# Will this change to a Trainium2 kernel pass its check?

The kernel runs 3 model parts in a row (unet, mamba780, pythia1b) on the 8 cores of one Trainium2 chip. It is written with Tile and Bass and kept as a source tree under src/, which a build step joins into one file. The check builds it, runs it in the instruction-level simulator with the race detector on, and compares the outputs with a reference. The source before the change passes.

## The change

~~~diff
--- a/src/common/exchange.py
+++ b/src/common/exchange.py
@@ -47,6 +47,24 @@
         r = arm.logical % CORES
         if r:
             k.pool.wait_ge(k.sem("p2p"), calls * len(engines(r)))
+            k.pool.wait_ge(k.sem("mn.sqa"), 5)
+        else:
+            k.pool.nop()
+DBG = [("un.q1", 1), ("un.k1", 1), ("un.q2", 1), ("un.k2", 1), ("un.nm", 2), ("un.res", 2), ("un.ln", 2)]
+def probe(k, name):
+    for arm in k.pool.switch_core_id(n=128):
+        r = arm.logical % CORES
+        if r == 0:
+            k.pool.nop()
+            continue
+        peer = get_cc_xor_peer_info(arm.logical, r)
+        mask = 1 << engines(r)[0]
+        k.pool.remote_sem_update(k.sem(DBG[r - 1][0]), k.sem("mn.sqa"), peer.peer_pid, peer.peer_routing_id, mask)
+def probe_wait(k, name):
+    for arm in k.pool.switch_core_id(n=128):
+        if arm.logical % CORES == 0:
+            for r in range(1, CORES):
+                k.pool.wait_ge(k.sem(DBG[r - 1][0]), DBG[r - 1][1] + (1 if name == "D" else 2))
         else:
             k.pool.nop()
 
--- a/src/pythia/output.py
+++ b/src/pythia/output.py
@@ -1,4 +1,4 @@
-from src.common.exchange import deal, to_all
+from src.common.exchange import deal, probe, probe_wait, to_all
 from src.common.kernel import ALU, AXIS
 from src.common.stream import RING, TURN, ring
 from src.common.turn import columns, turn
@@ -30,8 +30,11 @@
     s, v, p, dv = k.sb, k.dve, k.pool, k.sem("po.dv")
     v.wait_ge(k.sem("po.pe"), 1)
     v.tensor_copy(s["po"][:].rearrange("p c t -> p (c t)"), bank[:, 0 : TOK * CHUNKS]).then_inc(dv, 1)
+    p.wait_ge(ring(k, L_DN1), TURN * (L_DN1 // RING + 1))
+    probe(k, "D")
     p.wait_ge(dv, 3)
     deal(k, s["rv"][:], s["po"][:].rearrange("p c t -> p (c t)"), "R p (S f) -> S p R f", k.sem("po.r"), k.sem("mg.l"))
+    probe_wait(k, "D")
 def reduce_dve(k):
     s, v, dv = k.sb, k.dve, k.sem("po.dv")
     v.wait_ge(k.sem("po.r"), 16)
~~~

## Review

The change adds a probe that sends remote semaphore updates from Pool in src/common/exchange.py and waits for them after deal in src/pythia/output.py. What do the existing helpers in src/common/exchange.py do, and what surrounds the edited spot?

~~~text
$ cat -n src/common/exchange.py | sed -n '1,80p'
1	from concourse.replica_groups import get_cc_xor_peer_info
2	from src.common.kernel import CORES
3	PIECES = 64
4	def to_all(k, dst, src, pattern, arrived, local, **sizes):
5	    return k.pool.remote_dma_broadcast_einops(dst, src, remote_sem=arrived, local_sem=local, repeat=pattern, sizes=sizes or None)
6	def deal(k, dst, src, pattern, arrived, local):
7	    return k.pool.remote_dma_broadcast_einops(dst, src, remote_sem=arrived, local_sem=local, rearrange=pattern)
8	def arrival(k, n, piece):
9	    return k.sem(f"ag{n % 2}{piece}")
10	def gather160(k, n, buf, wide, fold, cut, sem, value):
11	    width = wide.shape[1]
12	    js = width // 128
13	    local = k.sem("agl")
14	    def straight(piece, a, b):
15	        to_all(k, buf[:, 0:8, a:b], wide[:, a:b], "R p t -> S p R t", arrival(k, n, piece), local)
16	    k.pool.wait_ge(sem, value - 1)
17	    straight("A", 0, cut)
18	    k.pool.wait_ge(sem, value)
19	    for h in range(2):
20	        to_all(k, buf[:, 8 + h, 0:width], fold[h : 32 * js : 2, :], "R (j c) t -> S (R c) (j t)", arrival(k, n, "F"), local, j=js)
21	    straight("B", cut, width)
22	def engines(rank):
23	    mask = get_cc_xor_peer_info(rank, rank).peer_dma_mask
24	    return [e for e in range(16) if mask >> e & 1]
25	GAIN = sum(len(engines(r)) for r in range(1, CORES))
26	def to_rank0(k, moves, sem):
27	    for arm in k.pool.switch_core_id(n=128):
28	        r = arm.logical % CORES
29	        if r == 0:
30	            k.pool.nop()
31	            continue
32	        peer = get_cc_xor_peer_info(arm.logical, r)
33	        assert peer.peer_dma_mask == sum(1 << e for e in engines(r))
34	        todo = moves(r)
35	        for i, (dst, src) in enumerate(todo):
36	            mask = sum(1 << e for e in engines(r)[i :: len(todo)])
37	            k.pool.remote_dma(dst, src, k.sem(sem), k.sem("p2p"), peer.peer_pid, peer.peer_routing_id, mask)
38	def on_rank0_wait(k, sem, value, ready):
39	    for arm in k.pool.switch_core_id(n=128):
40	        if arm.logical % CORES == 0:
41	            k.pool.wait_ge(k.sem(sem), value)
42	        else:
43	            k.pool.nop()
44	    k.pool.nop().then_inc(k.sem(ready), 1)
45	def sends_done(k, calls):
46	    for arm in k.pool.switch_core_id(n=128):
47	        r = arm.logical % CORES
48	        if r:
49	            k.pool.wait_ge(k.sem("p2p"), calls * len(engines(r)))
50	        else:
51	            k.pool.nop()
~~~

The file shows to_rank0 sending from every non-zero rank, and sends_done waiting on p2p where the change adds a wait for mn.sqa at 5. src/pythia/output.py now calls the probe once, while the new wait thresholds also allow other names. What do the edited function and its neighbours in src/pythia/output.py do?

~~~text
$ cat -n src/pythia/output.py | sed -n '1,80p'
1	from src.common.exchange import deal, to_all
2	from src.common.kernel import ALU, AXIS
3	from src.common.stream import RING, TURN, ring
4	from src.common.turn import columns, turn
5	from src.pythia.config import B_DOWN, B_O, CHUNKS, HEAD, TOK, UP
6	from src.pythia.plan import L_DN0, L_DN1, L_PO
7	def begin(k):
8	    k.dve.tensor_scalar(k.sb["eye8"][:], k.sb["eye"][:], 0.125, None, ALU.mult).then_inc(k.sem("po.dv"), 1)
9	    b = k.sb["pcol"]
10	    k.dve.tensor_tensor(b[:, B_O : B_O + 2], b[:, B_O : B_O + 2], b[:, B_DOWN : B_DOWN + 2], ALU.add).then_inc(k.sem("po.dv"), 1)
11	def partial(k, bank):
12	    s, pe = k.sb, k.pe
13	    pe.wait_ge(k.sem("po.dv"), 1)
14	    pe.wait_ge(k.sem("pn.ac"), 1)
15	    pe.matmul(bank[:, 0 : TOK * CHUNKS], s["eye8"][:], s["xT"][:].rearrange("p c t -> p (c t)"), start=True, stop=False, skip_group_check=True)
16	    pe.wait_ge(ring(k, L_PO), TURN * (L_PO // RING + 1))
17	    pe.wait_ge(k.sem("pa.dv"), 11)
18	    for o in range(CHUNKS):
19	        for m in range(2):
20	            pe.matmul(bank[:, TOK * o : TOK * o + TOK], s["pwo"][:, m, 128 * o : 128 * o + 128], s["mixT"][:, m], start=False, stop=False, skip_group_check=True)
21	    for load in (L_DN0, L_DN1):
22	        pe.wait_ge(ring(k, load), TURN * (load // RING + 1))
23	    pe.wait_ge(k.sem("pf.ac"), 1)
24	    for o in range(CHUNKS):
25	        for j in range(UP):
26	            mm = pe.matmul(bank[:, TOK * o : TOK * o + TOK], s["wdown"][:, j, 128 * o : 128 * o + 128], s["hid"][:, j], start=False,
27	                           stop=(j == UP - 1), skip_group_check=True)
28	    mm.then_inc(k.sem("po.pe"), 1)
29	def send(k, bank):
30	    s, v, p, dv = k.sb, k.dve, k.pool, k.sem("po.dv")
31	    v.wait_ge(k.sem("po.pe"), 1)
32	    v.tensor_copy(s["po"][:].rearrange("p c t -> p (c t)"), bank[:, 0 : TOK * CHUNKS]).then_inc(dv, 1)
33	    p.wait_ge(dv, 3)
34	    deal(k, s["rv"][:], s["po"][:].rearrange("p c t -> p (c t)"), "R p (S f) -> S p R f", k.sem("po.r"), k.sem("mg.l"))
35	def reduce_dve(k):
36	    s, v, dv = k.sb, k.dve, k.sem("po.dv")
37	    v.wait_ge(k.sem("po.r"), 16)
38	    v.tensor_reduce(s["ysl"][:].rearrange("p m t -> p (m t)"), s["rv"][:].rearrange("p r f -> p f r"), AXIS.X, ALU.add).then_inc(dv, 1)
39	    v.wait_ge(dv, 4)
40	    bias = s["pcol"][:, B_O : B_O + 2].unsqueeze(2).to_broadcast([128, 2, TOK])
41	    v.tensor_tensor(s["ysl"][:], s["ysl"][:], bias, ALU.add).then_inc(dv, 1)
42	def rows(k, bank):
43	    s, pe, v, p, dv = k.sb, k.pe, k.dve, k.pool, k.sem("po.dv")
44	    pe.wait_ge(dv, 5)
45	    turn(k, [(dst, s["ysl"][:, m]) for m, dst in enumerate(columns(bank[0:TOK], 2))]).then_inc(k.sem("po.pe"), 1)
46	    v.wait_ge(k.sem("po.pe"), 2)
47	    v.tensor_copy(s["y2s"][:], bank[0:TOK, 0:HEAD]).then_inc(dv, 1)
48	    p.wait_ge(dv, 6)
49	    to_all(k, s["y2row"][:], s["y2s"][:], "R p c -> S p (R c)", k.sem("po.y"), k.sem("mg.l"))
~~~

Which lines of src name mn.sqa or one of the seven semaphores un.q1, un.k1, un.q2, un.k2, un.nm, un.res and un.ln that the probe now increments?

~~~text
$ grep -rnE 'mn\.sqa|sqa|un\.|"un|\.q1|\.k1|\.nm|\.res|\.ln' src
src/mamba/proj.py:11:    k.pe.wait_ge(k.sem("un.y"), 4)
src/mamba/norm.py:6:SPLIT = (("mn.sqd", range(0, 6)), ("mn.sqa", range(6, 10)))
src/mamba/norm.py:15:        k.act.activation(sq[:, ch], y[:, ch], ACT.Square).then_inc(k.sem("mn.sqa"), 1)
src/mamba/rows.py:9:    p.wait_ge(k.sem("un.y"), 4)
src/schedule.py:52:    k.pe.wait_ge(k.sem("un.h"), 8)
src/schedule.py:89:    rows.residual(k)
src/schedule.py:125:    m_output.residual_rows(k, b[4], b[6])
src/schedule.py:132:    m_output.residual_turn(k, b[0])
src/schedule.py:185:    on_rank0_wait(k, "un.rows", GAIN, "y0.ok")
src/schedule.py:214:    with arena.section(k, "unet"):
src/unet/config.py:9:SHARD = {"unet_x": (None, EIGHT), "unet_w_c1": (None, None, EIGHT), "unet_w_c2": (None, None, EIGHT)}
src/unet/config.py:10:SHARD |= {f"unet_w_{x}": (None, PAIRS) for x in "qkv"} | {f"unet_b_{x}": (PAIRS,) for x in "qkv"}
src/unet/config.py:11:SHARD |= {"unet_w_o": (None, EIGHT)} | {f"unet_{x}": (EIGHT,) for x in VECTORS if x != "time"} | {"unet_time": (None, EIGHT)}
src/unet/output.py:7:    v, s, o, y, g, w, vec = k.dve, k.sb, k.sem("un.o"), k.sem("un.y"), k.sb["gB"], k.sb["wo"], k.sb["vec"]
src/unet/output.py:17:    pe, v, s, o, y = k.pe, k.dve, k.sb, k.sem("un.o"), k.sem("un.y")
src/unet/output.py:27:    k.sp.wait_ge(k.sem("un.y"), 4)
src/unet/output.py:28:    k.sp.dma_start(out=rows_view(dram)[:, :, 0:MINE], in_=k.sb["xt"][:]).then_inc(k.sem("un.own"), 16)
src/unet/output.py:30:    k.pool.wait_ge(k.sem("un.y"), 4)
src/unet/output.py:31:    to_rank0(k, lambda r: [(rows_view(dram)[:, :, MINE * r : MINE * r + MINE], k.sb["xt"][:])], "un.rows")
src/unet/plan.py:63:    return [_rows(k.sb[f"wc{c}"][:, :, j], k.ins[f"unet_w_c{c}"][j]) for j in js]
src/unet/plan.py:65:    dst, src, odd = k.sb[f"w{x}"], k.ins[f"unet_w_{x}"], k.rank(k.sp) % 2
src/unet/plan.py:68:    dst, src, odd = k.sb["wv"], k.ins["unet_w_v"], k.rank(k.act) % 2
src/unet/plan.py:71:    src, wo = k.ins["unet_w_o"], k.sb["wo"]
src/unet/conv.py:9:    pe, cv = k.pe, k.sem("un.cv")
src/unet/conv.py:34:    s, a, h = k.sb, k.act, k.sem("un.h")
src/unet/conv.py:42:    gather160(k, n, k.sb[buf], k.sb["h0"][:], k.sb["h1"], CUT, k.sem("un.h"), 2 * n + 2)
src/unet/conv.py:60:    vec, v, cv = k.sb["vec"], k.dve, k.sem("un.cv")
src/unet/conv.py:72:    s, vec, v, cv, dv = k.sb, k.sb["vec"], k.dve, k.sem("un.cv"), k.sem("un.res")
src/unet/conv.py:73:    v.wait_ge(k.sem("un.h"), 2)
src/unet/attention.py:12:        pe.wait_ge(k.sem("un.qa"), 1)
src/unet/attention.py:13:        pe.wait_ge(k.sem("un.qd"), 1)
src/unet/attention.py:15:        pe.wait_ge(k.sem("un.qa"), 2)
src/unet/attention.py:16:        pe.wait_ge(k.sem("un.qd"), 2)
src/unet/attention.py:18:        pe.wait_ge(k.sem("un.mx"), 2 * t - 2)
src/unet/attention.py:20:        pe.wait_ge(k.sem("un.ex"), 1)
src/unet/attention.py:22:    pe.matmul(hi[:], q[64:128, at : at + 128], key[64:128, :]).then_inc(k.sem("un.sc"), 1)
src/unet/attention.py:25:    v.wait_ge(k.sem("un.sc"), t + 1)
src/unet/attention.py:28:        v.tensor_reduce(k.sb["negm"][:, head, col : col + 1], k.ps[bank][:], AXIS.X, ALU.max, negate=True).then_inc(k.sem("un.mx"), 1)
src/unet/attention.py:35:    k.pe.wait_ge(k.sem("un.mx"), value)
src/unet/attention.py:38:    mm.then_inc(k.sem("un.st"), 1)
(84 lines in all)
~~~

Line 15 of src/mamba/norm.py increments mn.sqa per channel from the activation engine, and un.res is used in src/unet/conv.py line 72; the listing was cut. What is the order of calls in lines 1 to 80 of src/schedule.py?

~~~text
$ cat -n src/schedule.py | sed -n '1,80p'
1	from concourse import mybir
2	from src.common import arena, stream
3	from src.common.exchange import GAIN, PIECES, arrival, on_rank0_wait, sends_done
4	from src.common.kernel import BF
5	from src.common.warm import warm
6	from src.common.tables import EXP, GELU, SILU, SQRT, load_table
7	from src.mamba import conv as m_conv, decay, gate, norm, output as m_output, plan as mamba, prep, proj, rows, ssd
8	from src.pythia import attention as p_attention, ffn, norm as p_norm, output as p_output, plan as pythia, prep as p_prep, qkv as p_qkv
9	from src.unet import attention, conv, load, output, plan as unet
10	from src.unet.config import TAPS
11	def after_gather(k, n):
12	    k.sp.wait_ge(arrival(k, n, "B"), 16 * (n // 2 + 1))
13	def unet_layer(k):
14	    load.dmas(k)
15	    stream.issue(k, unet.L_C1, unet.taps(k, 1, TAPS[:2]))
16	    q, key = unet.query_key(k, "q"), unet.query_key(k, "k")
17	    load.turn(k)
18	    prep.columns_begin(k)
19	    rows.squares_begin(k)
20	    prep.masks(k)
21	    conv.block1(k)
22	    load.late_dmas(k)
23	    k.act.wait_ge(arrival(k, 0, "B"), 16)
24	    prep.dmas(k)
25	    warm(k, 22, k.ps[7])
26	    conv.convolve1(k)
27	    after_gather(k, 0)
28	    stream.issue(k, unet.L_C2, unet.taps(k, 2, TAPS) + q[:1])
29	    conv.block2(k)
30	    after_gather(k, 1)
31	    stream.issue(k, unet.L_K, key[:1] + q[1:] + key[1:])
32	    k.act.wait_ge(arrival(k, 1, "B"), 16)
33	    stream.issue_by(k.act, k.sem("w.v"), unet.value(k))
34	    stream.issue_by(k.act, k.sem("w.o"), unet.out(k))
35	    warm(k, 20, k.ps[0])
36	    conv.convolve2(k)
37	    k.pool.wait_ge(arrival(k, 1, "B"), 16)
38	    stream.issue_by(k.pool, k.sem("w.qkv"), pythia.attention(k, "q"))
39	    conv.block3(k)
40	    after_gather(k, 2)
41	    stream.issue(k, mamba.L_U, mamba.loads(k))
42	    stream.issue(k, pythia.L_KP, pythia.early(k))
43	    stream.issue(k, mamba.L_O, mamba.output_loads(k))
44	    k.pool.wait_ge(arrival(k, 2, "B"), 32)
45	    stream.issue_by(k.pool, k.sem("w.dt"), mamba.dt_loads(k))
46	    prep.columns(k, k.ps[7])
47	    prep.diagonals(k)
48	    warm(k, 18, k.ps[5])
49	    attention.run(k, p_prep.dmas)
50	    conv.send(k, 3, "gB")
51	    prep.gains(k)
52	    k.pe.wait_ge(k.sem("un.h"), 8)
53	    warm(k, 14, k.ps[5])
54	    output.project(k)
55	    p_prep.columns(k, k.ps[5])
56	    p_prep.keys(k, (k.ps[0], k.ps[1]), k.ps[7])
57	def mamba_stream(k, y0):
58	    after_gather(k, 4)
59	    stream.issue(k, pythia.L_VP, pythia.values(k) + pythia.up(k, 0) + pythia.up(k, 1))
60	    output.own_rows(k, y0)
61	    k.sp.wait_ge(k.sem("mj.pe"), 8)
62	    stream.issue(k, pythia.L_DN0, pythia.down(k, 0))
63	def mamba_layer(k, y0):
64	    b = k.ps
65	    k.pe.wait_ge(k.sem("pk.ac"), 6)
66	    output.turn_rows(k)
67	    norm.squares(k)
68	    proj.first(k, (b[3], b[1], b[2]))
69	    proj.dt(k, b[0])
70	    norm.sums(k, b[7])
71	    proj.channels(k, b[4], 128)
72	    decay.steps(k, b[0])
73	    proj.channels(k, b[5], 256)
74	    decay.cumulate(k, b[0])
75	    decay.fades(k, 0, b[7])
76	    norm.spread(k, b[6])
77	    m_conv.pad(k)
78	    decay.fades(k, 1, b[0])
79	    for x in (2, 0, 1, 3, 4):
80	        m_conv.scale(k, x)
~~~

The earlier grep was cut at 40 of 84 lines. Which lines name the exact seven probe semaphores or mn.sqa, with quotes around the name?

~~~text
$ grep -rnE '"(un\.(q1|k1|q2|k2|nm|res|ln)|mn\.sqa)"|f"un\.|f"mn\.' src
src/mamba/norm.py:6:SPLIT = (("mn.sqd", range(0, 6)), ("mn.sqa", range(6, 10)))
src/mamba/norm.py:15:        k.act.activation(sq[:, ch], y[:, ch], ACT.Square).then_inc(k.sem("mn.sqa"), 1)
src/unet/conv.py:72:    s, vec, v, cv, dv = k.sb, k.sb["vec"], k.dve, k.sem("un.cv"), k.sem("un.res")
src/unet/attention.py:98:    ln = k.sem("un.ln")
src/unet/attention.py:102:    a.activation(s[rec][:], s[rec][:], ACT.Exp, scale=-1.0).then_inc(k.sem("un.nm"), 1)
src/unet/attention.py:103:    v.wait_ge(k.sem("un.nm"), 1 + i)
src/unet/qkv.py:12:        for bank, name, done in ((0, "wq", "un.q1"), (1, "wk", "un.k1"))])
src/unet/qkv.py:20:    mm.then_inc(k.sem("un.q2"), 1)
src/unet/qkv.py:27:    mm.then_inc(k.sem("un.k2"), 1)
src/unet/qkv.py:37:    a.wait_ge(k.sem("un.q1"), 1)
src/unet/qkv.py:40:    a.wait_ge(k.sem("un.k2"), 1)
src/unet/qkv.py:42:    v.wait_ge(k.sem("un.k1"), 1)
src/unet/qkv.py:44:    v.wait_ge(k.sem("un.q2"), 1)
~~~

The grep showed mn.sqa incremented at line 15 of src/mamba/norm.py. Who waits for mn.sqa, and with what value, in that file?

~~~text
$ cat -n src/mamba/norm.py | sed -n '1,50p'
1	from src.common.exchange import arrival
2	from src.common.kernel import ACT, ALU
3	from src.common.roots import by_pool
4	from src.mamba.config import CH, CHUNKS, EPS
5	GATHER = 4
6	SPLIT = (("mn.sqd", range(0, 6)), ("mn.sqa", range(6, 10)))
7	def squares(k):
8	    y, sq = k.sb["yT"], k.sb["sq"]
9	    for eng in (k.dve, k.act):
10	        for piece, value in (("A", 48), ("F", 96), ("B", 48)):
11	            eng.wait_ge(arrival(k, GATHER, piece), value)
12	    for ch in SPLIT[0][1]:
13	        k.dve.tensor_tensor(sq[:, ch], y[:, ch], y[:, ch], ALU.mult).then_inc(k.sem("mn.sqd"), 1)
14	    for ch in SPLIT[1][1]:
15	        k.act.activation(sq[:, ch], y[:, ch], ACT.Square).then_inc(k.sem("mn.sqa"), 1)
16	def sums(k, bank):
17	    s, pe, v, tp, dv = k.sb, k.pe, k.dve, k.sem("mn.pe"), k.sem("mn.dv")
18	    for name, chunks in SPLIT:
19	        pe.wait_ge(k.sem(name), len(chunks))
20	    for i in range(3):
21	        for ch in range(CHUNKS):
22	            mm = pe.matmul(bank[:, i : i + 1], s["sq"][:, ch, 128 * i : 128 * i + 128], s["wcol"][:, ch : ch + 1], start=(ch == 0), stop=(ch == 9))
23	    mm.then_inc(tp, 1)
24	    v.wait_ge(tp, 1)
25	    v.tensor_scalar(s["rst"][:], bank[:, 0:3], 1.0 / CH, EPS, ALU.mult, ALU.add).then_inc(dv, 1)
26	    k.pool.wait_ge(dv, 1)
27	    by_pool(k, s["rst"][:]).then_inc(k.sem("mn.pool"), 1)
28	def spread(k, bank):
29	    s, pe, tp = k.sb, k.pe, k.sem("mn.pe")
30	    pe.wait_ge(k.sem("mn.pool"), 1)
31	    for i in range(3):
32	        mm = pe.matmul(bank[:, 128 * i : 128 * i + 128], s["rst"][:, i : i + 1].to_broadcast([128, 128]), s["eye"][:])
33	    mm.then_inc(tp, 1)
34	    k.dve.wait_ge(tp, 2)
35	    k.dve.tensor_copy(s["Rb"][:], bank[:, 0:384]).then_inc(k.sem("mn.dv"), 1)
~~~

PE waits for mn.sqa at line 19 of src/mamba/norm.py with 4. No definition of remote_sem_update was seen in src. Where does the library define or describe remote_sem_update?

~~~text
$ grep -rnE remote_sem_update lib/concourse
(library or docs, not printed)
~~~

The grep named the sems un.q1, un.k1, un.q2 and un.k2 in src/unet/qkv.py. How many times is each incremented in all, and which engine waits for each?

~~~text
$ cat -n src/unet/qkv.py | sed -n '1,60p'
1	from src.common.kernel import ACT, ALU
2	from src.common.project import pieces, whole
3	from src.common.stream import loaded
4	from src.unet.config import CHUNKS, CUT
5	from src.unet.plan import L_K, L_KS, L_Q, L_QS
6	def query_key(k):
7	    g = k.sb["gA"]
8	    k.pe.wait_ge(*loaded(k, L_Q))
9	    k.pe.wait_ge(*loaded(k, L_K))
10	    pieces(k, 2, 32, CUT, 512, [
11	        (k.ps[bank], lambda ch, w=k.sb[name]: w[:, ch, 0:128], lambda ch, a, b: g[:, ch, a:b], k.sem(done))
12	        for bank, name, done in ((0, "wq", "un.q1"), (1, "wk", "un.k1"))])
13	def shared_query(k):
14	    k.pe.wait_ge(*loaded(k, L_QS))
15	    for ch in range(CHUNKS):
16	        for half in range(2):
17	            at = 256 * half
18	            mm = k.pe.matmul(k.ps[3][64 * half : 64 * half + 64, 0:256], k.sb["wq"][:, ch, 128:192], k.sb["gA"][:, ch, at : at + 256],
19	                             start=(ch == 0), stop=(ch == 9), tile_position=(0, 64 * half))
20	    mm.then_inc(k.sem("un.q2"), 1)
21	def shared_key(k):
22	    k.pe.wait_ge(*loaded(k, L_KS))
23	    for ch in range(CHUNKS):
24	        for half in (0, 64):
25	            mm = k.pe.matmul(k.ps[2][half : half + 64, :], k.sb["wk"][:, ch, 128:192], k.sb["gA"][:, ch],
26	                             start=(ch == 0), stop=(ch == 9), tile_position=(0, half))
27	    mm.then_inc(k.sem("un.k2"), 1)
28	def value(k, blocks):
29	    g, w = k.sb["gA"], k.sb["wv"]
30	    k.pe.wait_ge(k.sem("w.v"), 16 * 6)
31	    for t in blocks:
32	        at = 160 * (t % 3)
33	        whole(k, k.ps[4 + t // 3][:, at : at + 160], lambda ch: g[:, ch, 128 * t : 128 * t + 128], lambda ch: w[:, ch, :], k.sem("un.v"))
34	def evacuate(k, act_gap):
35	    s, a, v, qa, qd = k.sb, k.act, k.dve, k.sem("un.qa"), k.sem("un.qd")
36	    a.wait_ge(k.sem("in.dv"), 9)
37	    a.wait_ge(k.sem("un.q1"), 1)
38	    a.activation(s["q0"][:], k.ps[0][:], ACT.Identity, bias=s["bcol"][:, 0:1], scale=0.125).then_inc(qa, 1)
39	    act_gap(k)
40	    a.wait_ge(k.sem("un.k2"), 1)
41	    a.activation(s["ks"][:], k.ps[2][:], ACT.Identity, bias=s["bcol"][:, 3:4]).then_inc(qa, 1)
42	    v.wait_ge(k.sem("un.k1"), 1)
43	    v.tensor_scalar(s["k0"][:], k.ps[1][:], s["bcol"][:, 2:3], None, ALU.add).then_inc(qd, 1)
44	    v.wait_ge(k.sem("un.q2"), 1)
45	    v.tensor_scalar(s["qs"][:], k.ps[3][:, 0:256], 0.125, s["bcol"][:, 1:2], ALU.mult, ALU.add).then_inc(qd, 1)
46	def evacuate_value(k):
47	    s, v = k.sb, k.dve
48	    v.wait_ge(k.sem("un.v"), 3)
49	    bias = s["bvb"][:].unsqueeze(1).to_broadcast([128, 3, 160])
50	    v.tensor_tensor(s["v0"][:, 0:3], k.ps[4][:, 0:480].rearrange("p (t c) -> p t c", t=3), bias, ALU.add)
51	    v.wait_ge(k.sem("un.v"), 4)
52	    v.tensor_tensor(s["v0"][:, 3], k.ps[5][:, 0:160], s["bvb"][:], ALU.add).then_inc(k.sem("un.qd"), 1)
~~~

The grep named un.ln at line 98 and un.nm at line 102 of src/unet/attention.py. How many increments does each receive in all, and what waits for them?

~~~text
$ cat -n src/unet/attention.py | sed -n '50,129p'
50	        pe.wait_ge(k.sem("un.qd"), 3)
51	    else:
52	        pe.wait_ge(ex, 2 * rt - 1)
53	    r = slice(128 * rt, 128 * rt + 128)
54	    for i, b in enumerate(TURNED[rt % 2]):
55	        mm = scores_t(k, k.ps[b], slice(0, 512), 64 * i, s["k0"][:, r], s["q0"][:], s["mrow"][:])
56	    mm.then_inc(k.sem("un.st"), 1)
57	    if rt == 3:
58	        a.wait_ge(k.sem("un.st"), 5)
59	        a.copy(s["mrowc"][:], k.ps[6][:, 0:256]).then_inc(ex, 1)
60	    a.wait_ge(k.sem("un.st"), 2 + rt if rt < 3 else 6)
61	    for i, b in enumerate(TURNED[rt % 2]):
62	        a.activation(s["pt"][:, i, rt], k.ps[b][:], ACT.Exp).then_inc(ex, 1)
63	def shared(k, pair):
64	    pe, a, s, ex = k.pe, k.act, k.sb, k.sem("un.ex")
65	    pe.wait_ge(ex, 8 if pair == 0 else 10)
66	    for rt in range(2):
67	        for half in range(2):
68	            r = slice(256 * pair + 128 * rt, 256 * pair + 128 * rt + 128)
69	            bank, cols = k.ps[TURNED[pair][half]], slice(256 * rt, 256 * rt + 256)
70	            mm = scores_t(k, bank, cols, 64 * half, s["ks"][:, r], s["qs"][:], s["mrowc"][:])
71	    mm.then_inc(k.sem("un.st"), 1)
72	    a.wait_ge(k.sem("un.st"), 7 + pair)
73	    for half in range(2):
74	        src = k.ps[TURNED[pair][half]][:].rearrange("p (r t) -> p r t", r=2)
75	        a.activation(s["ptc"][:, 2 * pair : 2 * pair + 2, 256 * half : 256 * half + 256], src, ACT.Exp).then_inc(ex, 1)
76	def mix_own(k, rt):
77	    k.pe.wait_ge(k.sem("un.ex"), 2 * rt + 3 if rt < 3 else 10)
78	    if rt == 0:
79	        k.pe.wait_ge(k.sem("un.mx"), 12)
80	    for bank in (0, 1):
81	        for head in range(2):
82	            val = k.sb["ones_bf"][:, 0:64] if bank else k.sb["v0"][:, rt, 64 * head : 64 * head + 64]
83	            mm = k.pe.matmul(k.ps[bank][64 * head : 64 * head + 64, :], val, k.sb["pt"][:, head, rt], start=(rt == 0), stop=(rt == 3),
84	                             tile_position=(0, 64 * head))
85	    if rt == 3:
86	        mm.then_inc(k.sem("un.st"), 1)
87	def mix_shared(k):
88	    k.pe.wait_ge(k.sem("un.ex"), 14)
89	    for rt in range(4):
90	        for bank, val in ((6, k.sb["v0"][:, rt, 128:160]), (7, k.sb["ones_bf"][:, 0:32])):
91	            for j in range(4):
92	                mm = k.pe.matmul(k.ps[bank][32 * j : 32 * j + 32, 0:128], val, k.sb["ptc"][:, rt, 128 * j : 128 * j + 128],
93	                                 start=(rt == 0), stop=(rt == 3), tile_position=(0, 32 * j))
94	    mm.then_inc(k.sem("un.st"), 1)
95	def normalize(k, i):
96	    a, v, s = k.act, k.dve, k.sb
97	    rec, mixed, sums, h = (("rec0", k.ps[0][:], k.ps[1][:], "h0"), ("rec1", k.ps[6][:, 0:128], k.ps[7][:, 0:128], "h1"))[i]
98	    ln = k.sem("un.ln")
99	    a.wait_ge(k.sem("un.st"), 9 + i)
100	    a.activation(s[rec][:], sums, ACT.Ln).then_inc(ln, 1)
101	    a.wait_ge(ln, 1 + i)
102	    a.activation(s[rec][:], s[rec][:], ACT.Exp, scale=-1.0).then_inc(k.sem("un.nm"), 1)
103	    v.wait_ge(k.sem("un.nm"), 1 + i)
104	    if i == 0:
105	        v.wait_ge(k.sem("agl"), PIECES * 3)
106	    v.tensor_tensor(s[h][:], mixed, s[rec][:], ALU.mult).then_inc(k.sem("un.h"), 1)
107	def run(k, act_gap):
108	    load_table(k, EXP_LN)
109	    qkv.query_key(k)
110	    qkv.shared_query(k)
111	    qkv.evacuate(k, act_gap)
112	    score(k, 0)
113	    score(k, 1)
114	    qkv.shared_key(k)
115	    score(k, 2)
116	    qkv.value(k, (0, 1))
117	    score(k, 3)
118	    qkv.value(k, (2, 3))
119	    for t in range(4):
120	        maximum(k, t)
121	    qkv.evacuate_value(k)
122	    score(k, 4)
123	    minus_max(k, k.ps[0], ((0, 0, range(4)), (64, 1, range(4))), 8)
124	    k.act.wait_ge(k.sem("un.st"), 1)
125	    k.act.copy(k.sb["mrow"][:], k.ps[0][:]).then_inc(k.sem("un.ex"), 1)
126	    own(k, 0)
127	    own(k, 1)
128	    score(k, 5)
129	    maximum(k, 4)
~~~

The grep named un.res as dv at line 72 of src/unet/conv.py. How many increments does un.res receive, and what waits for it?

~~~text
$ cat -n src/unet/conv.py | sed -n '32,100p'
32	    mm.then_inc(cv, 1)
33	def activate(k, n, src0, src1, func):
34	    s, a, h = k.sb, k.act, k.sem("un.h")
35	    if n:
36	        a.wait_ge(k.sem("agl"), PIECES * n)
37	    a.wait_ge(k.sem("gn.dv"), DVE_STEPS * n + 19)
38	    a.activation(s["h0"][:], src0, func, bias=s["gn_bi"][:, 0:1], scale=s["gn_sc"][:, 0:1]).then_inc(h, 1)
39	    a.wait_ge(k.sem("gn.dv"), DVE_STEPS * n + 20)
40	    a.activation(s["h1"][:], src1, func, bias=s["gn_bi"][:, 1:2], scale=s["gn_sc"][:, 1:2]).then_inc(h, 1)
41	def send(k, n, buf):
42	    gather160(k, n, k.sb[buf], k.sb["h0"][:], k.sb["h1"], CUT, k.sem("un.h"), 2 * n + 2)
43	def block1(k):
44	    s, vec, v, a = k.sb, k.sb["vec"], k.dve, k.act
45	    wide, fold = k.ps[0][:].bitcast(BF)[:, 0:512], k.ps[1][:].bitcast(BF)[:, 0:128]
46	    v.wait_ge(k.sem("in.pe"), 1)
47	    k.pe.wait_ge(k.sem("in.grp"), 1)
48	    moments_both(k, 0, wide, fold)
49	    load.first_vectors(k)
50	    combine(k, 0, vec[:, G1], vec[:, B1], vec[:, ZERO])
51	    a.wait_ge(k.sem("gn.dv"), 2)
52	    a.copy(s["x0"][:], wide)
53	    a.copy(s["x1"][:], fold)
54	    activate(k, 0, wide, fold, ACT.Silu)
55	    send(k, 0, "gA")
56	def convolve1(k):
57	    ready = [loaded(k, L_C1), loaded(k, L_C1 + 1), (k.sem("w.c1"), 48)]
58	    convolve(k, 0, k.sb["wc1"], ready, k.sb["gA"], k.ps[4], k.ps[5], load.vectors)
59	def block2(k):
60	    vec, v, cv = k.sb["vec"], k.dve, k.sem("un.cv")
61	    wide, fold = k.ps[4][:], k.ps[5][:, 0:128]
62	    v.wait_ge(k.sem("in.dv"), 9)
63	    for a, src in enumerate((wide, fold)):
64	        v.wait_ge(cv, 1 + a)
65	        moments(k, 1, a, src, vec[:, S1])
66	    combine(k, 1, vec[:, G2], vec[:, B2], vec[:, S1])
67	    activate(k, 1, wide, fold, ACT.Silu)
68	    send(k, 1, "gB")
69	def convolve2(k):
70	    convolve(k, 1, k.sb["wc2"], [loaded(k, L_C2 + n) for n in range(3)], k.sb["gB"], k.ps[2], k.ps[3])
71	def block3(k):
72	    s, vec, v, cv, dv = k.sb, k.sb["vec"], k.dve, k.sem("un.cv"), k.sem("un.res")
73	    v.wait_ge(k.sem("un.h"), 2)
74	    for a, (out, bank, x) in enumerate((("xn0", k.ps[2][:], "x0"), ("xn1", k.ps[3][:, 0:128], "x1"))):
75	        v.wait_ge(cv, 3 + a)
76	        v.scalar_tensor_tensor(s[out][:], bank, vec[:, S2, a : a + 1], s[x][:], ALU.add, ALU.add).then_inc(dv, 1)
77	        v.wait_ge(dv, 1 + a)
78	        moments(k, 2, a, s[out][:], vec[:, ZERO])
79	    combine(k, 2, vec[:, GA], vec[:, BA], vec[:, ZERO])
80	    activate(k, 2, s["xn0"][:], s["xn1"][:], ACT.Identity)
81	    send(k, 2, "gA")
~~~

un.nm, un.ln and un.res each receive two increments, un.q2 and un.k2 one. src/unet/qkv.py passes un.q1 and un.k1 into pieces of src/common/project.py. How many increments does pieces put on the semaphore it is given?

~~~text
$ grep -rnE . src/common/project.py
1:from src.common.exchange import arrival
2:ALL = range(10)
3:def pieces(k, n, value, cut, width, products):
4:    def part(product, chunks, a, b, first, last):
5:        bank, lhs, rhs, done = product
6:        for ch in chunks:
7:            mm = k.pe.matmul(bank[:, a:b], lhs(ch), rhs(ch, a, b), start=(first and ch == 0), stop=(last and ch == 7), skip_group_check=True)
8:        if last and done is not None:
9:            mm.then_inc(done, 1)
10:    k.pe.wait_ge(arrival(k, n, "A"), value)
11:    for p in products:
12:        part(p, range(8), 0, cut, True, False)
13:    k.pe.wait_ge(arrival(k, n, "F"), 2 * value)
14:    for p in products:
15:        part(p, (8, 9), 0, width, False, False)
16:    k.pe.wait_ge(arrival(k, n, "B"), value)
17:    for p in products:
18:        part(p, range(8), cut, width, False, True)
19:def whole(k, bank, lhs, rhs, done):
20:    for ch in ALL:
21:        mm = k.pe.matmul(bank, lhs(ch), rhs(ch), start=(ch == 0), stop=(ch == 9))
22:    mm.then_inc(done, 1)
23:def folded(k, bank, lhs, rhs, done):
24:    for ch in ALL:
25:        for j in range(4):
26:            mm = k.pe.matmul(bank[32 * j : 32 * j + 32, 0:128], lhs(ch), rhs(ch, j), start=(ch == 0), stop=(ch == 9), tile_position=(0, 32 * j))
27:    mm.then_inc(done, 1)
~~~

pieces puts one increment on un.q1 and un.k1. The grep of lib/concourse pointed to line 210 of lib/concourse/race_detector.pyi. What do the lines of that stub ahead of it say on increments by engines and by remote updates?

~~~text
$ cat -n lib/concourse/race_detector.pyi | sed -n '120,199p'
(library or docs, not printed)
~~~

The stub lines read name no refusal of a mixed semaphore. Does the changed kernel pass the check?

## Verdict

1. The change makes Pool of every rank wait for L_DN1, Pool of ranks 1 to 7 sends one data-less signal each to rank 0, and Pool of rank 0 waits for all seven after deal. sends_done adds mn.sqa at 5.
2. Counts: un.q1 and un.k1 get one increment (src/common/project.py line 9), un.q2 and un.k2 one (src/unet/qkv.py lines 20, 27), un.nm and un.ln two (src/unet/attention.py lines 100, 102), un.res two (src/unet/conv.py line 76). The thresholds 2, 2, 2, 2, 3, 3, 3 need the remote one. mn.sqa is 4 plus 1 (src/mamba/norm.py lines 6, 15).
3. Early increments: PE's mn.sqa wait (norm.py line 19) precedes mn.dv, which Pool awaits at line 26 before the probe. A sender's DVE has waited for gather 4 from every rank (lines 9 to 11) before mn.dv; rank 0 sends it after un.h, behind its waits on the seven semaphores. Closed.
4. Deadlock: PE awaits L_DN1 before po.pe (src/pythia/output.py lines 21, 22), and Pool awaited po.dv 3 behind that already, so the new wait adds no edge. A probe needs nothing from rank 0 after its wait. Closed.
5. Weighing most, still open: whether the simulator accepts one semaphore raised by an engine and a remote signal, and one increment per mask engine. The stub lines read name no refusal, and p2p counts likewise; likely accepted.

Forecast: passes.

## The check

~~~text
tile_stack_unet_mamba780_pythia1b.py: 39 modules, 1879 lines
Relative error of output 0 in the simulator: 2.766e-03
Relative error of output 1 in the simulator: 4.697e-03
Relative error of output 2 in the simulator: 5.477e-03
1 passed
~~~

## What the pass rests on

The changed kernel passed, so one semaphore may be raised by an engine and by a remote signal. The order that weighs most is the place of the probe, behind gather 4 and mn.dv on Pool of the sender. What does the check report if the seven signals are sent before conv.block1, with the same counts?

The late place of probe on Pool puts each signal after the waits that its semaphore had before: PE's wait for mn.sqa at 4 on the sender, and rank 0's waits for un.q1, un.k1, un.q2, un.k2, un.nm, un.res and un.ln. Sent before conv.block1, a signal can stand in for the increment of PE, ACT or DVE, so for example ACT on rank 0 can pass un.q1 at 1 before the query matmuls. The totals stay the same, so a failure comes from the lost order.

~~~diff
--- a/src/pythia/output.py
+++ b/src/pythia/output.py
@@ -31,7 +31,6 @@
     v.wait_ge(k.sem("po.pe"), 1)
     v.tensor_copy(s["po"][:].rearrange("p c t -> p (c t)"), bank[:, 0 : TOK * CHUNKS]).then_inc(dv, 1)
     p.wait_ge(ring(k, L_DN1), TURN * (L_DN1 // RING + 1))
-    probe(k, "D")
     p.wait_ge(dv, 3)
     deal(k, s["rv"][:], s["po"][:].rearrange("p c t -> p (c t)"), "R p (S f) -> S p R f", k.sem("po.r"), k.sem("mg.l"))
     probe_wait(k, "D")
--- a/src/schedule.py
+++ b/src/schedule.py
@@ -1,6 +1,6 @@
 from concourse import mybir
 from src.common import arena, stream
-from src.common.exchange import GAIN, PIECES, arrival, on_rank0_wait, sends_done
+from src.common.exchange import GAIN, PIECES, arrival, on_rank0_wait, probe, sends_done
 from src.common.kernel import BF
 from src.common.warm import warm
 from src.common.tables import EXP, GELU, SILU, SQRT, load_table
@@ -18,6 +18,7 @@
     prep.columns_begin(k)
     rows.squares_begin(k)
     prep.masks(k)
+    probe(k, "D")
     conv.block1(k)
     load.late_dmas(k)
     k.act.wait_ge(arrival(k, 0, "B"), 16)
~~~

The build should accept the kernel and the run should fail with a semaphore race from the race detector, likely on mn.sqa of a sender or on one of the seven un semaphores of rank 0.

~~~text
tile_stack_unet_mamba780_pythia1b.py: 39 modules, 1879 lines
E   concourse.bass_interp.WorkerRaceCondition: Worker process crashed during simulation: 1 (exit code 1)
E   Worker 1 raised bass_rust.SemaphoreRace: DVE (I-1188) waits for semaphore $112 un_res >= 1, which can be met by core 6 (I-304) (incremented it to 1) and also by DVE (I-1186) (incremented it to 2): on hardware the wait may pass after either.
1 failed
~~~

## Why

The changed kernel passed. The probe reuses seven semaphores of src/unet, such as un.res, and mn.sqa of src/mamba/norm.py. In send of src/pythia/output.py it stands behind gather 4, whose arrivals DVE and ACT await in norm.squares, and behind Pool's wait for mn.dv in norm.sums. With the probe moved before conv.block1 and the counts unchanged, worker 1 raised SemaphoreRace: DVE's wait for un_res at 1 could be met by core 6's signal or by DVE's own increment. That run shows that the place matters for un.res; it does not isolate gather 4 or mn.dv, and its message says nothing of mn.sqa and the other six. In these runs the un.res wait at 1 held where all further increments came after it, and failed where another core's signal could arrive before it.

Read before the verdict: src/common/exchange.py:1-80, src/pythia/output.py:1-80, src/schedule.py:1-80, src/mamba/norm.py:1-50, src/unet/qkv.py:1-60, src/unet/attention.py:50-129, src/unet/conv.py:32-100, lib/concourse/race_detector.pyi:120-199.
